# Will this change to a Trainium2 kernel pass its check?

The kernel runs 3 model parts in a row (pythia410, gru, glmedge) on the 8 cores of one Trainium2 chip. It is written with Tile and Bass and kept as a source tree under src/, which a build step joins into one file. The check builds it, runs it in the instruction-level simulator with the race detector on, and compares the outputs with a reference. The source before the change passes.

## The change

~~~diff
--- /dev/null
+++ b/src/common/exchange.py
@@ -0,0 +1,18 @@
+from concourse import mybir
+class Exchange:
+    def __init__(self, tc, lanes):
+        self.tc, self.pool, self.n = tc, lanes.pool, 0
+        self.sent, self.sends = tc.alloc_semaphore("sent"), 0
+    def gather(self, dst, src, pattern, *after):
+        return self._send(dst, src, dict(repeat=pattern), after)
+    def swap(self, dst, src, pattern, *after):
+        return self._send(dst, src, dict(rearrange=pattern), after)
+    def _send(self, dst, src, how, after):
+        g = self.pool.eng
+        arrive = self.tc.alloc_semaphore(f"arrive_{self.n}")
+        self.n += 1
+        self.pool.wait(*after)
+        ins = g.remote_dma_broadcast_einops(dst, src, remote_sem=arrive, local_sem=self.sent, **how)
+        self.sends += g.remote_dma_broadcast_local_sem_inc
+        return (arrive, ins.ins.remote_sem_inc()), (self.sent, self.sends)
+
--- /dev/null
+++ b/src/common/lanes.py
@@ -0,0 +1,18 @@
+class Lane:
+    def __init__(self, tc, eng, name):
+        self.eng, self.sem, self.n, self.seen = eng, tc.alloc_semaphore(f"lane_{name}"), 0, {}
+    def mark(self, ins):
+        ins.then_inc(self.sem, 1)
+        self.n += 1
+        return self.sem, self.n
+    def wait(self, *marks):
+        for sem, n in filter(None, marks):
+            if self.seen.get(sem.num, 0) < n:
+                self.eng.wait_ge(sem, n)
+                self.seen[sem.num] = n
+class Lanes:
+    def __init__(self, tc):
+        nc = tc.nc
+        self.pe, self.act, self.dve = Lane(tc, nc.tensor, "pe"), Lane(tc, nc.scalar, "act"), Lane(tc, nc.vector, "dve")
+        self.pool, self.sp = Lane(tc, nc.gpsimd, "pool"), Lane(tc, nc.sync, "sp")
+
--- a/src/gru/layer.py
+++ b/src/gru/layer.py
@@ -1,4 +1,8 @@
+from types import SimpleNamespace
 from src.common.base import ACT, ALL, ALU, BF16, F32, P, PSUM, bass, gather, identity, rsqrt
+from src.common.exchange import Exchange
+from src.common.lanes import Lanes
+from src.gru import steps
 N, KT = 512, 8
 def spec():
     n = "gru_"
@@ -38,12 +42,6 @@
         nc.sync.dma_start(out=x[:], in_=odd.rearrange("k p t -> p k t"))
         xm = cp.tile([P, N], BF16, name="xm")
         nc.sync.dma_start(out=xm[:], in_=odd[bass.ds(pid, 1)].rearrange("k p t -> (k p) t"))
-        drive = cp.tile([P, 3, N], F32, name="drive")
-        for g in range(3):
-            ps = mp.tile([P, 512], F32, name="ps", tag="mm")
-            for k in range(KT):
-                nc.tensor.matmul(ps[:], win[:, k, g, :], x[:, k, :], start=(k == 0), stop=(k == KT - 1))
-            nc.vector.tensor_scalar(drive[:, g, :], ps[:], col[:, 20 + g:21 + g], None, op0=ALU.add)
         h0 = cp.tile([64, 9, P], BF16, name="h0")
         nc.sync.dma_start(out=h0[:, 0:8, :], in_=i["h0"].rearrange("b (k p) -> b k p", p=P))
         nc.sync.dma_start(out=h0[:, 8, :], in_=i["h0"][:, bass.ds(pid * P, P)])
@@ -54,31 +52,22 @@
         nc.vector.tensor_copy(hT[:, 0], tps[:, 0:8])
         state = cp.tile([P, 64], F32, name="state")
         nc.vector.tensor_copy(state[:], tps[:, 8, :])
-        mine = cp.tile([P, 8, 64], BF16, name="mine")
-        for s in range(8):
-            ps = mp.tile([P, 3, 64], F32, name="rec", tag="mm")
-            for g in range(3):
-                for k in range(KT):
-                    nc.tensor.matmul(ps[:, g, :], wbk[:, k, g, :], hT[:, s, k, :], start=(k == 0), stop=(k == KT - 1))
-            ss = slice(s * 64, (s + 1) * 64)
-            a = wp.tile([P, 2, 64], F32, name="a")
-            nc.vector.tensor_tensor(a[:], ps[:, 0:2, :], drive[:, 0:2, ss], op=ALU.add)
-            th = wp.tile([P, 2, 64], F32, name="th")
-            nc.scalar.activation(th[:], a[:], ACT.Tanh, scale=0.5)
-            rb = wp.tile([P, 64], F32, name="rb")
-            nc.vector.scalar_tensor_tensor(rb[:], th[:, 0, :], 1.0, ps[:, 2, :], op0=ALU.add, op1=ALU.mult)
-            nn = wp.tile([P, 64], F32, name="nn")
-            nc.vector.scalar_tensor_tensor(nn[:], rb[:], 0.5, drive[:, 2, ss], op0=ALU.mult, op1=ALU.add)
-            nt = wp.tile([P, 64], F32, name="nt")
-            nc.scalar.activation(nt[:], nn[:], ACT.Tanh)
-            df = wp.tile([P, 64], F32, name="df")
-            nc.vector.tensor_tensor(df[:], state[:], nt[:], op=ALU.subtract)
-            zd = wp.tile([P, 64], F32, name="zd")
-            nc.vector.scalar_tensor_tensor(zd[:], th[:, 1, :], 1.0, df[:], op0=ALU.add, op1=ALU.mult)
-            nc.vector.scalar_tensor_tensor(state[:], zd[:], 0.5, nt[:], op0=ALU.mult, op1=ALU.add)
-            nc.vector.tensor_copy(mine[:, s, :], state[:])
-            every = gather(tc, f"g1s{s}", mine[:, s, :], (P, 64))
-            nc.sync.dma_start(out=hT[:, s + 1], in_=every.rearrange("k p t -> p k t"))
+        m = SimpleNamespace(x=x, win=win, wbk=wbk, ones=ones, hT=hT, state=state)
+        m.brow = cp.tile([1, 3, P], BF16, name="brow")
+        for g in range(3):
+            nc.sync.dma_start(out=m.brow[:, g, :], in_=i["b_in"].rearrange("(o c) -> o c", o=1)[:, bass.ds(pid * P + g * 1024, P)])
+        for k, w in (("th", 2), ("rb", 1), ("nt", 1), ("z", 1), ("u", 1), ("v", 1), ("w", 1)):
+            setattr(m, k, cp.tile([P, w * 64], F32, name=f"m_{k}"))
+        m.mine = cp.tile([P, 2, 64], BF16, name="m_mine")
+        m.banks = [tp.tile([P, 512], F32, name=f"bank{k}", tag="tps") for k in range(2)]
+        m.bank_free, m.sent, m.x_in, m.state_in, m.th_free = [None, None], [None, None], None, None, None
+        with tc.tile_critical(name="gru_steps"):
+            L = Lanes(tc)
+            X = Exchange(tc, L)
+            for s in range(8):
+                steps.step(L, X, m, s)
+            L.pe.wait(m.state_in)
+            L.pool.wait(*m.sent)
         ps = mp.tile([P, 512], F32, name="po", tag="mm")
         for k in range(KT):
             nc.tensor.matmul(ps[:].rearrange("p (s t) -> p s t", t=64), wo[:, k, :], hT[:, 1:9, k, :], start=(k == 0), stop=(k == KT - 1))
--- /dev/null
+++ b/src/gru/steps.py
@@ -0,0 +1,37 @@
+from src.common.base import ACT, ALU
+KT, B = 8, 64
+def step(L, X, m, s):
+    pe, act, dve = L.pe, L.act, L.dve
+    bank = m.banks[s % 2]
+    r, z, nd, nb = (bank[:, a * B:(a + 1) * B] for a in range(4))
+    nc, ss = pe.eng, slice(s * B, (s + 1) * B)
+    pe.wait(m.x_in, m.bank_free[s % 2])
+    for g, out in enumerate((r, z, nd)):
+        nc.matmul(out, m.brow[0:1, g, :], m.ones[0:1, 0:B], start=(g == 0), stop=False)
+        for k in range(KT):
+            nc.matmul(out, m.win[:, k, g, :], m.x[:, k, ss], start=False, stop=False)
+    pe.wait(m.state_in)
+    for g, out in ((0, r), (1, z), (2, nb)):
+        for k in range(KT):
+            ins = nc.matmul(out, m.wbk[:, k, g, :], m.hT[:, s, k, :], start=False, stop=(g == 2 and k == KT - 1))
+    done = pe.mark(ins)
+    act.wait(done, m.th_free)
+    t = act.mark(act.eng.activation(m.th[:], bank[:, 0:2 * B], ACT.Tanh, scale=0.5))
+    dve.wait(t, done)
+    a = dve.mark(dve.eng.scalar_tensor_tensor(m.rb[:], m.th[:, 0:B], 1.0, nb, op0=ALU.add, op1=ALU.mult))
+    dve.wait(a)
+    a = dve.mark(dve.eng.scalar_tensor_tensor(m.rb[:], m.rb[:], 0.5, nd, op0=ALU.mult, op1=ALU.add))
+    m.bank_free[s % 2] = a
+    act.wait(a)
+    n = act.mark(act.eng.activation(m.nt[:], m.rb[:], ACT.Tanh))
+    zz = dve.mark(dve.eng.tensor_scalar(m.z[:], m.th[:, B:2 * B], 0.5, 0.5, op0=ALU.mult, op1=ALU.add))
+    dve.wait(zz)
+    m.th_free = dve.mark(dve.eng.tensor_scalar(m.u[:], m.z[:], -1.0, 1.0, op0=ALU.mult, op1=ALU.add))
+    v = dve.mark(dve.eng.tensor_tensor(m.v[:], m.z[:], m.state[:], op=ALU.mult))
+    dve.wait(n, m.th_free)
+    w = dve.mark(dve.eng.tensor_tensor(m.w[:], m.nt[:], m.u[:], op=ALU.mult))
+    dve.wait(w, v, m.sent[s % 2])
+    out = dve.mark(dve.eng.tensor_tensor(m.mine[:, s % 2, :], m.w[:], m.v[:], op=ALU.add))
+    dve.mark(dve.eng.tensor_tensor(m.state[:], m.w[:], m.v[:], op=ALU.add))
+    m.state_in, m.sent[s % 2] = X.gather(m.hT[:, s + 1], m.mine[:, s % 2, :], "R p t -> S p R t", out)
+
~~~

## Review

The change replaces Tile-ordered recurrent steps in src/gru/layer.py by a manually synchronised critical section with new files exchange.py, lanes.py and steps.py. src/gru/layer.py imports gather from src/common/base.py. How does the shared gather send data?

~~~text
$ cat -n src/common/base.py | sed -n '1,36p'
1	import concourse.bass as bass
2	from concourse import mybir
3	from concourse.kernels.custom_comms import collective
4	F32, BF16 = mybir.dt.float32, mybir.dt.bfloat16
5	ACT, ALU, AX = mybir.ActivationFunctionType, mybir.AluOpType, mybir.AxisListType
6	PSUM = bass.MemoryType.PSUM
7	P, CORES = 128, 8
8	ALL = ("core_a", "core_b", "hbm")
9	FAR = -(2.0 ** 99)
10	def identity(nc, tile):
11	    nc.gpsimd.memset(tile[:], 0.0)
12	    nc.gpsimd.affine_select(tile[:], tile[:], pattern=[[-1, P]], compare_op=ALU.not_equal, fill=1.0, base=0, channel_multiplier=1)
13	def rsqrt(nc, pool, out, v, eps):
14	    n, I32 = v.shape[1], mybir.dt.int32
15	    w, y, a = (pool.tile([P, n], F32, name=f"rsq{k}", tag=f"rsq{k}") for k in range(3))
16	    nc.vector.tensor_scalar(w[:], v, eps, None, op0=ALU.add)
17	    nc.vector.tensor_scalar(a[:].bitcast(I32), w[:].bitcast(I32), 1, None, op0=ALU.arith_shift_right)
18	    nc.vector.tensor_scalar(y[:].bitcast(I32), a[:].bitcast(I32), -1, 1597463007, op0=ALU.mult, op1=ALU.add)
19	    for k in range(4):
20	        nc.vector.tensor_tensor(a[:], w[:], y[:], op=ALU.mult)
21	        nc.vector.scalar_tensor_tensor(a[:], a[:], -0.5, y[:], op0=ALU.mult, op1=ALU.mult)
22	        nc.vector.scalar_tensor_tensor(out if k == 3 else y[:], a[:], 1.5, y[:], op0=ALU.add, op1=ALU.mult)
23	def gather(tc, name, src, shape):
24	    nc = tc.nc
25	    mine = nc.dram_tensor(f"{name}_in", list(shape), BF16)
26	    every = nc.dram_tensor(f"{name}_out", [CORES, *shape], BF16)
27	    nc.sync.dma_start(out=mine[:, :], in_=src)
28	    collective(tc, "AllGather", ALU.bypass, [list(range(CORES))], ins=[mine[:, :]], outs=[every[:, :, :]])
29	    return every
30	def scatter_sum(tc, name, src, shape):
31	    nc = tc.nc
32	    parts = nc.dram_tensor(f"{name}_in", [CORES, *shape], BF16)
33	    mine = nc.dram_tensor(f"{name}_out", list(shape), BF16)
34	    nc.sync.dma_start(out=parts.rearrange("c p f -> p c f"), in_=src)
35	    collective(tc, "ReduceScatter", ALU.add, [list(range(CORES))], ins=[parts[:, :, :]], outs=[mine[:, :]])
36	    return mine
~~~

Those lines show gather as SBUF to DRAM and a collective; the load into hT stood in src/gru/layer.py, and the change sends straight into peers' hT. Candidate hazards: peers' SBUF still in use, shared sent count, and PSUM start flags in one bank. What order does src/main.py run the layers in?

~~~text
$ grep -rnE . src/main.py
1:from src.glmedge import layer as glm
2:from src.gru import layer as gru
3:from src.pythia410 import layer as pythia
4:def input_shard_spec():
5:    return pythia.spec() | gru.spec() | glm.spec()
6:def tile_stack_pythia410_gru_glmedge_kernel(tc, ins, outs):
7:    odd = pythia.run(tc, ins, outs[0])
8:    yT, rows = gru.run(tc, ins, odd, outs[1])
9:    glm.run(tc, ins, yT, rows, outs[2])
~~~

The lines of src/common/base.py show that gather needs all 8 cores through a collective, while the new exchange has no wait of its own for a peer before its first send. Where do the libraries define remote_dma_broadcast_einops, its increments, and remote_sem_inc?

~~~text
$ grep -rnE 'remote_dma_broadcast|remote_sem_inc|local_sem_inc' lib/concourse
(library or docs, not printed)
~~~

The earlier grep pointed to lib/concourse/bass.py lines 811 to 867 for the broadcast. Where do the docs pages speak of remote broadcasts and a peer's readiness?

~~~text
$ grep -rnE 'remote_dma|peer|tile_critical|other cores?' docs
(library or docs, not printed)
~~~

The docs grep pointed to 02-tile.md lines 118 to 180. What does a critical section order for peers and same-engine accesses?

~~~text
$ cat -n docs/trainium-docs/programming-models/02-tile.md | sed -n '114,184p'
(library or docs, not printed)
~~~

src/main.py runs pythia, gru, glmedge. What does src/pythia410/layer.py do after its last gather?

~~~text
$ cat -n src/pythia410/layer.py | sed -n '115,187p'
115	                mx = wp.tile([P, 3], F32, name="mx")
116	                nc_ = -(-nk // 512)
117	                for c in range(nc_):
118	                    n = min(512, nk - c * 512)
119	                    s = mp.tile([P, 512], F32, name="s", tag="mm")
120	                    last = c == nc_ - 1
121	                    nc.tensor.matmul(s[:, 0:n], qk[0:64, h, ts], qk[0:64, 2 + h, c * 512:c * 512 + n], start=True, stop=not last)
122	                    if last:
123	                        nc.tensor.matmul(s[:, n - P:n], ident[:], mask[:, 0, :], start=False, stop=True)
124	                    nc.vector.tensor_reduce(mx[:, c:c + 1], s[:, 0:n], axis=AX.X, op=ALU.max)
125	                nm = wp.tile([P, 1], BF16, name="nm")
126	                nc.vector.tensor_reduce(nm[:], mx[:, 0:nc_], axis=AX.X, op=ALU.max, negate=True)
127	                tm = tp.tile([P, 1024], BF16, name="tm", tag="tps")
128	                nc.tensor.transpose(tm[64:65, 0:P], nm[:], ident[:])
129	                nc.vector.tensor_copy(qk[64:65, h, ts], tm[64:65, 0:P])
130	                pT = wp.tile([P, NT, P], BF16, name="pT")
131	                for j0 in range(0, t + 1, 4):
132	                    jn = min(4, t + 1 - j0)
133	                    s = mp.tile([P, 4, P], F32, name="sT", tag="mm")
134	                    for j in range(j0, j0 + jn):
135	                        js = slice(j * P, (j + 1) * P)
136	                        nc.tensor.matmul(s[:, j - j0, :], qk[:, 2 + h, js], qk[:, h, ts], start=True, stop=(j != t))
137	                        if j == t:
138	                            nc.tensor.matmul(s[:, j - j0, :], ident[:], mask[:, 1, :], start=False, stop=True)
139	                    nc.scalar.activation(pT[:, j0:j0 + jn, :], s[:, 0:jn, :], ACT.Exp, scale=0.125)
140	                o = mp.tile([P, 512], F32, name="o", tag="mm")
141	                for j in range(t + 1):
142	                    nc.tensor.matmul(o[:, 0:65], pT[:, j, :], va[:, j, h, :], start=(j == 0), stop=(j == t))
143	                rc = wp.tile([P, 1], F32, name="rc")
144	                nc.vector.reciprocal(rc[:], o[:, 64:65])
145	                nc.vector.tensor_scalar(mix[:, h, :], o[:, 0:64], rc[:], None, op0=ALU.mult)
146	            tm = tp.tile([P, 1024], BF16, name="tmx", tag="tps")
147	            nc.tensor.transpose(tm[:, 0:P], mix[:].rearrange("p h e -> p (h e)"), ident[:])
148	            nc.vector.tensor_copy(mixT[:, ts], tm[:, 0:P])
149	        part = cp.tile([P, CORES, T], BF16, name="part")
150	        for c0 in range(0, T, 512):
151	            n = min(512, T - c0)
152	            hid = wp.tile([P, 4, 512], BF16, name="hid")
153	            for h in range(4):
154	                ps = mp.tile([P, 512], F32, name="ph", tag="mm")
155	                for k in range(KT):
156	                    nc.tensor.matmul(ps[:, 0:n], wup[:, k, h * P:(h + 1) * P], xT[:, k, c0:c0 + n], start=(k == 0), stop=(k == KT - 1))
157	                nc.scalar.activation(hid[:, h, 0:n], ps[:, 0:n], ACT.Gelu_apprx_tanh, bias=bup[:, h:h + 1])
158	            for d in range(CORES):
159	                ds = slice(d * P, (d + 1) * P)
160	                ps = mp.tile([P, 512], F32, name="pd", tag="mm")
161	                nc.tensor.matmul(ps[:, 0:n], wo[:, ds], mixT[:, c0:c0 + n], start=True, stop=False)
162	                for k in range(4):
163	                    nc.tensor.matmul(ps[:, 0:n], wdn[:, k, ds], hid[:, k, 0:n], start=False, stop=(k == 3))
164	                nc.vector.tensor_copy(part[:, d, c0:c0 + n], ps[:, 0:n])
165	        mine = scatter_sum(tc, "p1rs", part[:], (P, T))
166	        sm = cp.tile([P, T], BF16, name="sm")
167	        nc.sync.dma_start(out=sm[:], in_=mine[:, :])
168	        xc = cp.tile([P, NT, P], BF16, name="xc")
169	        nc.sync.dma_start(out=xc[:], in_=i["x"].rearrange("(t p) c -> p t c", p=P)[:, :, bass.ds(pid * P, P)])
170	        y0T = cp.tile([P, T], BF16, name="y0T")
171	        rows = cp.tile([P, NT, P], BF16, name="rows")
172	        for t in range(NT):
173	            ts = slice(t * P, (t + 1) * P)
174	            tx = tp.tile([P, 1024], BF16, name="txc", tag="tps")
175	            nc.tensor.transpose(tx[:, 0:P], xc[:, t, :], ident[:])
176	            s = wp.tile([P, P], F32, name="s1")
177	            nc.vector.scalar_tensor_tensor(s[:], tx[:, 0:P], bout[:], sm[:, ts], op0=ALU.add, op1=ALU.add)
178	            nc.vector.tensor_copy(y0T[:, ts], s[:])
179	            ty = tp.tile([P, 1024], BF16, name="ty", tag="tps")
180	            nc.tensor.transpose(ty[:, 0:P], y0T[:, ts], ident[:])
181	            nc.vector.tensor_copy(rows[:, t, :], ty[:, 0:P])
182	        every = gather(tc, "p1ag", rows[:].rearrange("p t c -> p (t c)"), (P, T))
183	        for c in range(CORES):
184	            nc.sync.dma_start(out=out.rearrange("(t p) c -> p t c", p=P)[:, :, c * P:(c + 1) * P], in_=every[c].rearrange("p (t c) -> p t c", c=P))
185	        odd = cp.tile([P, 512], BF16, name="odd")
186	        nc.vector.tensor_copy(odd[:], y0T[:, 1:1024:2])
187	        return gather(tc, "p1odd", odd[:], (P, 512))
~~~

src/pythia410/layer.py lines 182 to 187 end with two gathers, each fed from SBUF; the DMAs from every to out (lines 183 and 184) stand between them. The bank of steps.py opens one group with start for g equal to 0 and closes it at the last nb matmul. The sent semaphore counts several broadcasts that may be in flight together. Which docs lines describe semaphore races or the shared counts of several DMAs in flight?

~~~text
$ grep -rnE '[Rr]ace detector|SemaphoreRace|semaphore race|in flight.*semaphore|same semaphore|start=True|start flag|local_sem' docs/trainium-docs
(library or docs, not printed)
~~~

The docs grep pointed to 05-dma-engines.md line 152 on two DMAs in flight sharing one semaphore, which fits sent in the new Exchange. What exactly does that passage state about such a wait?

~~~text
$ cat -n docs/trainium-docs/engines/05-dma-engines.md | sed -n '144,182p'
(library or docs, not printed)
~~~

The grep for the broadcast pointed to lib/concourse/tile.py lines 647 to 677, where a broadcast's local count appears. What do those lines say on local_sem?

~~~text
$ cat -n lib/concourse/tile.py | sed -n '590,668p'
(library or docs, not printed)
~~~

05-dma-engines.md line 152 says that, with two DMAs in flight on one semaphore, early completions of the later DMA can fill the count awaited for the earlier one, which is the shape of sent. Which comments in the library's own collectives say what the detector accepts when a later send shares the local count?

~~~text
$ grep -rnE 'race detector|make up (the|its) count|later send|two sends|sends? (still )?in flight|one local sem|cumulative' lib/concourse/kernels/custom_comms
(library or docs, not printed)
~~~

The grep pointed to ring_allgather_16_cores.py lines 718 to 720 on cumulative counts. Does that text say a threshold met by a mix of two transfers is unsafe, and how does that code avoid it, for comparison with sent?

~~~text
$ cat -n lib/concourse/kernels/custom_comms/ring_allgather_16_cores.py | sed -n '708,785p'
(library or docs, not printed)
~~~

The comment in ring_allgather_16_cores.py lines 718 to 724 says of its receive semaphores that a single cumulative one could reach its threshold through engines of different steps; that code keeps them per direction and step parity. Exchange keeps one sent count for both parities. The detector's rule for local counts was not read. Does the check report sent?

## Verdict

1. The change replaces gather through DRAM plus a tracked load into hT (src/gru/layer.py) by broadcasts into hT inside a critical section, where Tile adds no waits between the instructions.
2. Bank: one start for g equal to 0, one stop at the last nb matmul, disjoint columns; bank_free follows the ACT and DVE reads through t and a. Closed on the diff.
3. DVE and ACT tiles rb, th, z, u, v, w, nt, state: each overwrite of values read earlier follows a wait on the reading engine's lane, at a count that covers those reads. Closed on steps.py.
4. Peers' hT: step 0 depends on x, loaded from the p1odd gather (src/pythia410/layer.py line 187); what follows its feed from SBUF there is the collective on DRAM tensors. Likely closed, since the collective's body was not read. Each step has its own arrive and hT slot.
5. sent: Pool waits for out alone, so send s+1 starts when this core's arrivals of step s are in, with no wait on the local completion of send s. DVE at step s+2 waits for the cumulative count of send s, which increments of send s+1 can make up. A proof through peers' arrivals could cover it, but the detector's rule was not read. This stays open and weighs most.

Forecast: semaphore race.

## The check

~~~text
tile_stack_pythia410_gru_glmedge.py: 8 modules, 584 lines
E   concourse.bass_interp.WorkerRaceCondition: Worker process crashed during simulation: 1 (exit code 1), 2 (exit code 1), 3 (exit code 1), 4 (exit code 1), 5 (exit code 1), 6 (exit code 1), 7 (exit code 1), 8 (exit code 1)
E   Worker 1 raised bass_rust.SemaphoreRace: DVE (I-2331) waits for semaphore $109 sent >= 16, which can be met by Pool (I-2184) (incremented it to 16) and also by Pool (I-2258) (incremented it to 32): on hardware the wait may pass after either.
E   (The other workers' errors are in this exception's `raised`, and on stderr.)
1 failed
~~~

## Finding the cause

The check did report sent: DVE waits for at least 16, and two Pool sends, one raising it to 16 and one to 32, can both meet that wait. The remedy under test gives each parity of m.mine its own count, as its two halves are reused two steps apart. Does that clear the report, and does another one lie behind it?

src/common/exchange.py line 5, added by the change, allocates one sent for every send, and lines 15 to 17 return a cumulative count. Line 14 has Pool wait for out alone, so the send of step 1 starts without the local completion of the send of step 0. At step 2 src/gru/steps.py line 33 makes DVE wait for 16 before line 34 overwrites the first half of m.mine; both sends may be open then, and increments of the later one can complete the count. With one semaphore per parity, the send of step s+2 follows the DVE wait for the send of step s.

~~~diff
--- a/src/common/exchange.py
+++ b/src/common/exchange.py
@@ -2,7 +2,7 @@
 class Exchange:
     def __init__(self, tc, lanes):
         self.tc, self.pool, self.n = tc, lanes.pool, 0
-        self.sent, self.sends = tc.alloc_semaphore("sent"), 0
+        self.sent, self.sends = [tc.alloc_semaphore(f"sent_{k}") for k in range(2)], [0, 0]
     def gather(self, dst, src, pattern, *after):
         return self._send(dst, src, dict(repeat=pattern), after)
     def swap(self, dst, src, pattern, *after):
@@ -10,9 +10,10 @@
     def _send(self, dst, src, how, after):
         g = self.pool.eng
         arrive = self.tc.alloc_semaphore(f"arrive_{self.n}")
+        k = self.n % 2
         self.n += 1
         self.pool.wait(*after)
-        ins = g.remote_dma_broadcast_einops(dst, src, remote_sem=arrive, local_sem=self.sent, **how)
-        self.sends += g.remote_dma_broadcast_local_sem_inc
-        return (arrive, ins.ins.remote_sem_inc()), (self.sent, self.sends)
+        ins = g.remote_dma_broadcast_einops(dst, src, remote_sem=arrive, local_sem=self.sent[k], **how)
+        self.sends[k] += g.remote_dma_broadcast_local_sem_inc
+        return (arrive, ins.ins.remote_sem_inc()), (self.sent[k], self.sends[k])
 
~~~

The report on sent likely disappears, because each parity's count then has at most one open send when DVE waits on it. The kernel likely passes; the remaining risk is a report about the first remote writes into hT or about arrive, for which the collective's body was not read.

~~~text
tile_stack_pythia410_gru_glmedge.py: 8 modules, 585 lines
Relative error of output 0 in the simulator: 3.741e-03
Relative error of output 1 in the simulator: 5.032e-03
Relative error of output 2 in the simulator: 6.118e-03
1 passed
~~~

The fix was run again with one part left out at a time (lines of the changed kernel):
- src/common/exchange.py:5: needed; without it: E   TypeError: 'bass_rust.SemaphoreHandle' object is not subscriptable
- src/common/exchange.py:13: needed; without it: E   NameError: name 'k' is not defined
- src/common/exchange.py:15: needed; without it: E   TypeError: 'list' object is not an instance of 'SemaphoreHandle'

## Why

In src/common/exchange.py the change gave all sends one semaphore, sent, with a cumulative count. Pool waited for out before a send, but not for the previous send's local completion. In src/gru/steps.py DVE waits, from step 2 on, for the count of the send of two steps before, then overwrites that half of m.mine. The SemaphoreRace names a DVE wait for 16 and two Pool sends that can meet it, one incrementing sent to 16, the other to 32. With one semaphore per step parity, the only change in the second run, the kernel passed. The runs with one part left out ended in TypeError or NameError and show nothing further about the order.

In these runs, one cumulative local count failed where the next send could also meet DVE's wait for an earlier send; a count per parity, with DVE's wait for a send ahead of the next send on that count, held.

Read before the verdict: src/common/base.py:1-36, docs/trainium-docs/programming-models/02-tile.md:114-184, src/pythia410/layer.py:115-187, docs/trainium-docs/engines/05-dma-engines.md:144-182, lib/concourse/tile.py:590-668, lib/concourse/kernels/custom_comms/ring_allgather_16_cores.py:708-785.
